# Will this change to a Trainium2 kernel pass its check?

The kernel runs 3 model parts in a row (whispe, codegen350, persimmon) on the 8 cores of one Trainium2 chip. It is written with Tile and Bass and kept as a source tree under src/, which a build step joins into one file. The check builds it, runs it in the instruction-level simulator with the race detector on, and compares the outputs with a reference. The source before the change passes.

## The change

~~~diff
--- a/src/codegen350/mlp.py
+++ b/src/codegen350/mlp.py
@@ -1,5 +1,5 @@
 from src.common.arena import Banks
-from src.common.env import ACT, BF16, P, RANKS
+from src.common.env import ACT, BF16, F32, P, RANKS
 from src.common.mlp import Partial, hidden, total
 from src.codegen350 import config as C
 def _cols(b):
@@ -21,12 +21,11 @@
         x.scatter(x.inbox.parts[self.b][:], self.part[:].rearrange("p s f -> p (s f)"))
 def finish(env, st, y0, b, bank):
     own = slice(b * C.BLOCK, (b + 1) * C.BLOCK)
-    ps, sums = env.arena.norm_bank(bank, "c_sum")
-    total(env, ps, env.exchange.inbox.parts[b][:].rearrange("p r (k i) -> p r k i", i=C.BLOCK), env.consts.ident, [y0[:, :, own]])
+    ps = env.arena.bank(bank, [P, C.KT, C.BLOCK], F32, "c_sum")
+    total(env, ps[:], env.exchange.inbox.parts[b][:].rearrange("p r (k i) -> p r k i", i=C.BLOCK), env.consts.ident, [y0[:, :, own]])
     for ct in range(C.KT):
         env.bias.onto_features("c.b_down", ps[:, ct, :], ct, True)
-    env.nc.vector.tensor_copy(st.y1[:, :, own], ps)
-    return sums
+    env.nc.vector.tensor_copy(st.y1[:, :, own], ps[:])
 def rows_out(env, st, bank):
     nc, y1 = env.nc, env.exchange.inbox.y1
     ps = env.arena.bank(bank, [C.OWN, C.DIM], BF16, "c_rows")
--- a/src/codegen350/norm_in.py
+++ b/src/codegen350/norm_in.py
@@ -1,7 +1,12 @@
+from src.common.env import F32, P
 from src.common.norms import norm_columns
 from src.codegen350 import config as C
-def norm_in(env, st, pool, y0, b, sums):
-    x = y0[:, :, b * C.BLOCK : (b + 1) * C.BLOCK]
-    yield from norm_columns(env, pool, sums, st.h_own[:, b, :, :], x, x, C.EPS)
-    env.exchange.gather(env.exchange.inbox.h[b][:].rearrange("p r k i -> p r (k i)"), st.h_own[:, b, :, :].rearrange("p k i -> p (k i)"))
+def norm_in(env, st, pool, y0, bank):
+    x = y0[:, :, : C.OWN]
+    sums = env.arena.bank(bank, [P, 2, C.OWN], F32, "c_ln")
+    def sent(first):
+        b, box = first // C.BLOCK, env.exchange.inbox
+        env.exchange.gather(box.h[b][:].rearrange("p r k i -> p r (k i)"), st.h_own[:, b, :, :].rearrange("p k i -> p (k i)"))
+    outs = {b * C.BLOCK: st.h_own[:, b, :, :] for b in (1, 0)}
+    yield from norm_columns(env, pool, sums, outs, x, x, C.EPS, sent)
 
--- a/src/common/arena.py
+++ b/src/common/arena.py
@@ -14,13 +14,13 @@
 _W3 = _row(_end(_W2), ("p.w_up", 32768), ("p.w_down", 32768))
 _HID = _row(0, *[(f"w.hid{b}", 2048) for b in BLOCKS])
 _P_ACT = _row(_W1["w.w_o"][0], ("p.hid", 4096), ("p.xn_own", 512), ("p.twice", 1024))
-_IN = _row(_end(_W3), *[(f"in.mix{b}", 512) for b in BLOCKS], *[(f"in.h{b}", 4096) for b in BLOCKS], *[(f"in.parts{b}", 4096) for b in BLOCKS], ("in.cols", 1024))
+_IN = _row(_end(_W3), ("in.mix0", 1024), ("in.mix1", 512), *[(f"in.h{b}", 4096) for b in BLOCKS], *[(f"in.parts{b}", 4096) for b in BLOCKS], ("in.cols", 1024))
 _FRONT = _row(_end(_IN), *[(f"w.x{t}", 2048) for t in range(6)], ("w.q", 1536), ("w.k", 1536), ("w.v", 1536), ("w.h", 12288))
 _SOFT = _row(_end(_IN), *[(f"w.p{i}", 1536) for i in BLOCKS], *[(f"w.pt{i}", 1536) for i in BLOCKS])
 _C_ACT = _row(_end(_IN), ("c.h_own", 1024), ("c.q", 1024), ("c.k", 1024), ("c.v", 1024), ("c.mix", 1024), ("c.hid", 4096),
               *[(f"c.p{i}", 1024) for i in range(2)], *[(f"c.pt{i}", 1024) for i in range(2)], ("c.y1", 1024))
 _PART = _row(_FRONT["w.h"][0], ("part0", 4096), ("part1", 4096), ("w.rows", 2048), ("c.rows", 2048))
-_BACK = _row(_end(_FRONT), *[(f"w.mix{b}", 512) for b in BLOCKS], ("w.x1", 3072), *[(f"w.h2_own{b}", 512) for b in BLOCKS], ("w.y0", 1536), ("w.own", 2048))
+_BACK = _row(_end(_FRONT), ("w.mix0", 1024), ("w.mix1", 512), ("w.x1", 3072), *[(f"w.h2_own{b}", 512) for b in BLOCKS], ("w.y0", 1536), ("w.own", 2048))
 _P_BACK = _row(_end(_FRONT), ("p.x_flat", 1024), ("p.y2", 1024), ("p.pos0", 1024), ("p.pos1", 1024))
 PLAN = {**_W1, **_W2, **_W3, **_HID, **_P_ACT, **_IN, **_FRONT, **_SOFT, **_C_ACT, **_PART, **_BACK, **_P_BACK}
 class Arena:
@@ -36,9 +36,6 @@
         return self.sbuf.tile(list(shape), dtype, name=name.replace(".", "_"), offset=at)
     def bank(self, first, shape, dtype, name):
         return self.psum.tile(list(shape), dtype, name=name, tag=f"bank{first}_{name}", offset=first * BANK)
-    def norm_bank(self, first, name):
-        both = self.bank(first, [128, 320], FLOAT32, name)
-        return both[:, :256].rearrange("p (k i) -> p k i", k=8), both[:, 256:].rearrange("p (j i) -> p j i", j=2)
 class Banks:
     def __init__(self, arena, firsts, name):
         self.arena, self.firsts, self.name, self.n = arena, firsts, name, 0
--- a/src/common/exchange.py
+++ b/src/common/exchange.py
@@ -5,7 +5,7 @@
 class Inbox:
     def __init__(self, env):
         a, nc = env.arena, env.nc
-        self.mix = [a.place(f"in.mix{b}", [P, RANKS, 32], BF16) for b in range(3)]
+        self.mix = [a.place(f"in.mix{g}", [P, RANKS, n], BF16) for g, n in enumerate((64, 32))]
         self.h = [a.place(f"in.h{b}", [P, RANKS, 8, 32], BF16) for b in range(3)]
         self.parts = [a.place(f"in.parts{b}", [P, RANKS, 256], BF16) for b in range(3)]
         self.cols = a.place("in.cols", [P, RANKS, 2, 32], BF16)
--- a/src/common/mlp.py
+++ b/src/common/mlp.py
@@ -34,8 +34,8 @@
             nc.scalar.copy(dst, src)
         else:
             nc.vector.tensor_copy(dst, src)
-def total(env, ps, parts, ident, more=()):
+def total(env, ps, parts, ident, more=(), start=True):
     terms = [parts[:, r, :] for r in range(8)] + list(more)
     for n, term in enumerate(terms):
-        env.nc.tensor.matmul(ps, ident[:], term, start=n == 0, stop=False, skip_group_check=True)
+        env.nc.tensor.matmul(ps, ident[:], term, start=start and n == 0, stop=False, skip_group_check=True)
 
--- a/src/common/norms.py
+++ b/src/common/norms.py
@@ -14,7 +14,7 @@
         env.nc.scalar.activation(out, turned, ACT.Identity, bias=bias, scale=gain)
     else:
         env.nc.vector.tensor_scalar(out, turned, gain, bias, op0=ALU.mult, op1=ALU.add)
-def norm_columns(env, pool, sums, out, x, x_bf16, eps):
+def norm_columns(env, pool, sums, outs, x, x_bf16, eps, sent):
     nc = env.nc
     _, tiles, n = x.shape
     dim = tiles * P
@@ -22,13 +22,17 @@
     for t in range(tiles):
         nc.tensor.matmul(sums[:, 0, :], env.consts.ones[:], x_bf16[:, t, :], start=t == 0, stop=t == tiles - 1)
     yield
-    c = pool.tile(wide, F32, name="lc_c")
+    c = pool.tile(wide, F32, name="lc_c", bufs=1)
     nc.vector.scalar_tensor_tensor(c[:], sums[:, 0, :].unsqueeze(1).broadcast_to(wide), -1.0 / dim, x, op0=ALU.mult, op1=ALU.add)
-    sq = pool.tile(wide, BF16, name="lc_sq")
+    sq = pool.tile(wide, BF16, name="lc_sq", bufs=1)
     nc.scalar.activation(sq[:], c[:], ACT.Square)
     for t in range(tiles):
         nc.tensor.matmul(sums[:, 1, :], env.consts.ones[:], sq[:, t, :], start=t == 0, stop=t == tiles - 1)
     yield
     h = rsqrt(env, pool, sums[:, 1, :], 1.0 / dim, eps)
-    nc.vector.scalar_tensor_tensor(out, c[:], -2.0, h[:].unsqueeze(1).broadcast_to(wide), op0=ALU.mult, op1=ALU.mult)
+    for first, out in outs.items():
+        part = slice(first, first + out.shape[2])
+        scale = h[:, part].unsqueeze(1).broadcast_to(list(out.shape))
+        nc.vector.scalar_tensor_tensor(out, c[:, :, part], -2.0, scale, op0=ALU.mult, op1=ALU.mult)
+        sent(first)
 
--- a/src/common/rsqrt.py
+++ b/src/common/rsqrt.py
@@ -4,8 +4,8 @@
 def rsqrt(env, pool, total, scale, eps):
     nc = env.nc
     shape = list(total.shape)
-    v, g, h, t = (pool.tile(shape, F32, name=f"rs_{n}") for n in "vght")
-    bits = pool.tile(shape, U32, name="rs_bits")
+    v, g, h, t = (pool.tile(shape, F32, name=f"rs_{n}", bufs=1) for n in "vght")
+    bits = pool.tile(shape, U32, name="rs_bits", bufs=1)
     nc.vector.tensor_scalar(v[:], total, scale, eps, op0=ALU.mult, op1=ALU.add)
     nc.vector.tensor_single_scalar(bits[:], v[:].bitcast(U32), 1, op=ALU.logical_shift_right)
     nc.vector.tensor_scalar(bits[:], bits[:], -1.0, float(MAGIC), op0=ALU.mult, op1=ALU.add)
--- a/src/persimmon/norm_in.py
+++ b/src/persimmon/norm_in.py
@@ -1,6 +1,8 @@
+from src.common.env import F32, P
 from src.common.norms import norm_columns
 from src.persimmon import config as C
-def norm_in(env, st, pool, y1, sums):
-    yield from norm_columns(env, pool, sums, st.xn_own[:], y1, y1, C.EPS)
-    env.exchange.gather(env.exchange.inbox.h[2][:].rearrange("p r k i -> p r (k i)"), st.xn_own[:].rearrange("p k i -> p (k i)"))
+def norm_in(env, st, pool, y1, bank):
+    sums = env.arena.bank(bank, [P, 2, C.BLOCK], F32, "p_ln")
+    send = lambda _: env.exchange.gather(env.exchange.inbox.h[2][:].rearrange("p r k i -> p r (k i)"), st.xn_own[:].rearrange("p k i -> p (k i)"))
+    yield from norm_columns(env, pool, sums, {0: st.xn_own[:]}, y1, y1, C.EPS, send)
 
--- a/src/schedule.py
+++ b/src/schedule.py
@@ -65,7 +65,7 @@
     warm(env, 3)
     norm.affine(2)
     project.turned("k", 2)
-    att = w_attention.attention(env, w, pool, (1, 0, 2))
+    att = w_attention.attention(env, w, pool, (2, 3, 0, 1, 4, 5))
     play(att)
     project.values(2)
     project.turned("q", 2)
@@ -73,49 +73,52 @@
 def whispe_attention(env, const, pool, w, att):
     fold = w_setup.fold(env, w, const)
     play((att, 2), fold)
-    for _ in range(5):
+    for _ in range(8):
         play(att, fold)
-    merge = w_merge.merge(env, w, pool, 1)
-    play(att, fold, merge, att, merge, att, merge, (att, 2))
     merge = w_merge.merge(env, w, pool, 0)
-    play(fold, merge, att, merge, att, merge)
+    play(merge, (att, 2), merge, att, merge, att, merge)
     drain(att, fold)
 def whispe_mlp(env, const, pool, w, c, p):
-    weave(chain(w_mlp.up(env, w, 1), w_mlp.down(env, w, 1, part(env, 0))), w_merge.merge(env, w, pool, 2), first=1)
+    warm = env.consts.warm
+    merge = w_merge.merge(env, w, pool, 1)
+    play(merge)
     c_setup.turn(env, c, const, pool)
+    warm(env, 4, 0)
+    fold = c_setup.fold(env, c, const)
+    weave(chain(w_mlp.up(env, w, 1), w_mlp.up(env, w, 0)), merge, every=2)
+    weave(w_mlp.down(env, w, 1, part(env, 0)), fold)
+    weave(w_mlp.down(env, w, 0, part(env, 1)), fold)
     c_setup.place(env, c)
-    fold = c_setup.fold(env, c, const)
-    play(fold)
-    weave(w_mlp.up(env, w, 0), chain(fold))
-    norm = codegen_norm(env, pool, w, c, 1, 6)
-    play((norm, 2))
-    weave(w_mlp.down(env, w, 0, part(env, 1)), norm)
+    finish = w_mlp.Finish(env, w, 0, 6)
+    up = w_mlp.up(env, w, 2)
+    play(up, up)
+    finish.take(1, True)
     p_setup.turn(env, p, const)
-    weave(w_mlp.up(env, w, 2), fold)
+    play(up, up)
+    finish.take(0, False)
+    finish.write()
+    norm = c_norm.norm_in(env, c, pool, w.y0, 7)
+    weave(w_mlp.down(env, w, 2, part(env, 0)), norm)
     drain(fold)
-def codegen_norm(env, pool, w, c, b, bank):
-    sums = w_mlp.finish(env, w, b, bank)
-    yield
-    yield from c_norm.norm_in(env, c, pool, w.y0, b, sums)
 def codegen(env, const, pool, w, c, p):
     project = c_qkv.Project(env, c, pool)
     fold = p_setup.fold(env, p, const)
-    norm = codegen_norm(env, pool, w, c, 0, 7)
-    play((norm, 2))
-    weave(chain(project.run(1), project.queries(1)), norm)
+    drain(project.run(1), project.queries(1))
     weave(c_mlp.up(env, c, 1), fold)
     drain(project.run(0))
     down = [c_mlp.Down(env, c, b, part(env, b)) for b in (0, 1)]
     weave(c_attention.attention(env, c, pool, 1), down[1].mlp())
     drain(down[1].attention())
-    weave(w_mlp.down(env, w, 2, part(env, 0)), fold)
-    sums = c_mlp.finish(env, c, w.y0, 1, 7)
+    drain(fold)
+    last = w_mlp.Finish(env, w, 1, 6)
+    last.take(2, True)
+    last.write()
+    c_mlp.finish(env, c, w.y0, 1, 7)
     p_setup.place(env, p)
     y1 = c.y1[:, :, 32:64]
-    weave(p_norm.norm_in(env, p, pool, y1, sums), project.queries(0))
+    weave(p_norm.norm_in(env, p, pool, y1, 6), project.queries(0))
     p_finish.send_residual(env, p, y1)
-    drain(fold, c_mlp.up(env, c, 0))
-    w_mlp.finish(env, w, 2, 6)
+    drain(c_mlp.up(env, c, 0))
     att = c_attention.attention(env, c, pool, 0)
     play((att, 2))
     weave(p_mlp.up(env, p), att)
--- a/src/whispe/attention.py
+++ b/src/whispe/attention.py
@@ -2,25 +2,26 @@
 from src.common.env import ALU, F32, P
 from src.common.softmax import Pipeline, Unit
 from src.whispe import config as C
-def attention(env, st, pool, blocks):
-    a, nc = env.arena, env.nc
+def attention(env, st, pool, order):
+    a, nc, box = env.arena, env.nc, env.exchange.inbox
     rings = (Ring(a, [f"w.{n}{i}" for i in range(3)]) for n in ("p", "pt"))
-    pipe = Pipeline(env, pool, Banks(a, (0, 2), "w_s"), Banks(a, (4, 5), "w_t"), *rings)
-    units, banks = [], {}
-    for b in blocks:
-        for qt in (2 * b, 2 * b + 1):
-            for h in range(C.HEADS_HERE):
-                units.append(Unit(st.q, st.k, st.v, h, C.HEAD_DIM, qt, C.TOKENS, False, lambda qt=qt: mixed(qt)))
+    pipe = Pipeline(env, pool, Banks(a, (0, 2), "w_s"), Banks(a, (4,), "w_t"), *rings)
+    units, banks, left = [], {}, [4, 2]
+    for qt in order:
+        for h in range(C.HEADS_HERE):
+            units.append(Unit(st.q, st.k, st.v, h, C.HEAD_DIM, qt, C.TOKENS, False, lambda qt=qt: mixed(qt)))
     def mixed(qt):
         if qt not in banks:
             banks[qt] = a.bank(6, [P, P], F32, "w_m")
         return banks[qt]
     def after(u):
-        if u.e.start:
-            b, first = u.qt // 2, u.qt % 2 * 4
-            out, src = st.mix[b][:, first : first + 4, :], mixed(u.qt)[:].rearrange("p (s i) -> p s i", s=4)
-            nc.vector.tensor_scalar(out, src, st.cols.col("b_v"), None, op0=ALU.add)
-            if first:
-                env.exchange.scatter(env.exchange.inbox.mix[b][:], st.mix[b][:].rearrange("p s i -> p (s i)"))
+        if u.e.start == 0:
+            return
+        g, b, first = u.qt // 4, u.qt // 2 % 2, u.qt % 2 * 4
+        out, src = st.mix[g][:, first : first + 4, b * C.BLOCK : (b + 1) * C.BLOCK], mixed(u.qt)[:].rearrange("p (s i) -> p s i", s=4)
+        nc.vector.tensor_scalar(out, src, st.cols.col("b_v"), None, op0=ALU.add)
+        left[g] -= 1
+        if not left[g]:
+            env.exchange.scatter(box.mix[g][:], st.mix[g][:].rearrange("p s i -> p (s i)"))
     return pipe.run(units, after, {-1: 3, 0: 5, 1: 2, 2: 2, **{i: 1 for i in range(3, 12)}})
 
--- a/src/whispe/config.py
+++ b/src/whispe/config.py
@@ -5,6 +5,7 @@
 BLOCK, BLOCKS = 32, 3
 SPAN = 256
 OWN = BLOCK * BLOCKS
+GROUPS = ((0, 64), (64, 96))
 KT = DIM // 128
 HT = HIDDEN // 8 // 128
 TT = TOKENS // 128
--- a/src/whispe/merge.py
+++ b/src/whispe/merge.py
@@ -1,19 +1,27 @@
-from src.common.env import BF16, P
+from src.common.env import BF16, F32, P
 from src.common.norms import norm_columns
 from src.whispe import config as C
-def merge(env, st, pool, b):
+def merge(env, st, pool, g):
     nc, box = env.nc, env.exchange.inbox
-    own = slice(b * C.BLOCK, (b + 1) * C.BLOCK)
-    y, sums = env.arena.norm_bank(7, "w_y")
+    first, last = C.GROUPS[g]
+    own = slice(first, last)
+    y = env.arena.bank(7, [P, C.KT, last - first], F32, "w_y")
     for ct in range(C.KT):
-        cols = slice(ct * P, (ct + 1) * P)
-        nc.tensor.matmul(y[:, ct, :], st.own[:, cols], env.consts.ident[: C.OWN, own], start=True, stop=False, skip_group_check=True)
+        nc.tensor.matmul(y[:, ct, :], st.own[:, ct * P : (ct + 1) * P], env.consts.ident[: C.OWN, own], start=ct == 0, stop=False, skip_group_check=True)
+    for ct in range(C.KT):
         env.bias.onto_features("w.b_o", y[:, ct, :], ct, False)
+    yield
+    for ct in range(C.KT):
         for r in range(C.KT):
-            nc.tensor.matmul(y[:, ct, :], st.w_o[:, r, cols], box.mix[b][:, r, :], start=False, stop=r == C.KT - 1, skip_group_check=True)
-    near = pool.tile([P, C.KT, C.BLOCK], BF16, name="x1_near")
-    nc.vector.tensor_copy(near[:], y)
-    nc.scalar.copy(st.x1[:, :, own], y)
-    yield from norm_columns(env, pool, sums, st.h2_own[b][:], st.x1[:, :, own], near[:], C.EPS)
-    env.exchange.gather(box.h[b][:].rearrange("p r k i -> p r (k i)"), st.h2_own[b][:].rearrange("p k i -> p (k i)"))
+            nc.tensor.matmul(y[:, ct, :], st.w_o[:, r, ct * P : (ct + 1) * P], box.mix[g][:, r, :], start=False, stop=r == C.KT - 1, skip_group_check=True)
+    near = pool.tile([P, C.KT, last - first], BF16, name="x1_near", bufs=1)
+    nc.vector.tensor_copy(near[:], y[:])
+    nc.scalar.copy(st.x1[:, :, own], y[:])
+    sums = env.arena.bank(5, [P, 2, last - first], F32, "w_ln")
+    blocks = {f - first: f // C.BLOCK for f in range(first, last, C.BLOCK)}
+    outs = {f: st.h2_own[b][:] for f, b in reversed(blocks.items())}
+    def sent(f):
+        b = blocks[f]
+        env.exchange.gather(box.h[b][:].rearrange("p r k i -> p r (k i)"), st.h2_own[b][:].rearrange("p k i -> p (k i)"))
+    yield from norm_columns(env, pool, sums, outs, st.x1[:, :, own], near[:], C.EPS, sent)
 
--- a/src/whispe/mlp.py
+++ b/src/whispe/mlp.py
@@ -10,14 +10,20 @@
     terms = [(st.w_down[:, ht, :], st.hid[b][:, ht, :]) for ht in range(C.HT)]
     yield from Partial(env, Banks(env.arena, banks, "w_dn"), part, C.KT, ("dve", "act")).add(terms, True, True)
     env.exchange.scatter(env.exchange.inbox.parts[b][:], part[:].rearrange("p s f -> p (s f)"))
-def finish(env, st, b, bank):
-    own = slice(b * C.BLOCK, (b + 1) * C.BLOCK)
-    ps, sums = env.arena.norm_bank(bank, "w_sum")
-    total(env, ps.rearrange("p k i -> p (k i)"), env.exchange.inbox.parts[b], env.consts.ident)
-    for ct in range(C.KT):
-        env.bias.onto_features("w.b_down", ps[:, ct, :], ct, True)
-    env.nc.vector.tensor_tensor(st.y0[:, :, own], ps, st.x1[:, :, own], op=ALU.add)
-    return sums
+class Finish:
+    def __init__(self, env, st, g, bank):
+        self.env, self.st = env, st
+        self.first, self.last = C.GROUPS[g]
+        self.ps = env.arena.bank(bank, [P, C.KT, self.last - self.first], F32, "w_sum")
+    def take(self, b, start):
+        at = b * C.BLOCK - self.first
+        parts = self.env.exchange.inbox.parts[b][:].rearrange("p r (k i) -> p r k i", i=C.BLOCK)
+        total(self.env, self.ps[:, :, at : at + C.BLOCK], parts, self.env.consts.ident, start=start)
+    def write(self):
+        own = slice(self.first, self.last)
+        for ct in range(C.KT):
+            self.env.bias.onto_features("w.b_down", self.ps[:, ct, :], ct, True)
+        self.env.nc.vector.tensor_tensor(self.st.y0[:, :, own], self.ps[:], self.st.x1[:, :, own], op=ALU.add)
 def rows_out(env, st, bank):
     nc, y0 = env.nc, env.exchange.inbox.y0
     ps = env.arena.bank(bank, [C.OWN, C.DIM], BF16, "w_rows")
--- a/src/whispe/setup.py
+++ b/src/whispe/setup.py
@@ -35,7 +35,7 @@
     st.h = a.place("w.h", [P, C.KT, C.TOKENS], BF16)
     st.q, st.k = (a.place(f"w.{n}", [P, C.TOKENS], BF16) for n in "qk")
     st.v = a.place("w.v", [P, C.TT, P], BF16)
-    st.mix = [a.place(f"w.mix{b}", [P, RANKS, C.BLOCK], BF16) for b in blocks]
+    st.mix = [a.place(f"w.mix{g}", [P, RANKS, b - a0], BF16) for g, (a0, b) in enumerate(C.GROUPS)]
     st.x1 = a.place("w.x1", [P, C.KT, C.OWN], F32)
     st.h2_own = [a.place(f"w.h2_own{b}", [P, C.KT, C.BLOCK], BF16) for b in blocks]
     st.y0 = a.place("w.y0", [P, C.KT, C.OWN], BF16)
~~~

## Review

The diff changes the _IN and _BACK rows of src/common/arena.py, widening in.mix0 and w.mix0 to 1024 bytes and dropping the third mix. The question: which regions lie over which offsets, and how do place and bank register tiles that share bytes or a PSUM bank?

~~~text
$ cat -n src/common/arena.py | sed -n '1,60p'
1	from concourse import mybir
2	BANK, FLOAT32 = 2048, mybir.dt.float32
3	BLOCKS = range(3)
4	def _row(base, *items):
5	    out = {}
6	    for name, size in items:
7	        out[name] = (base, size)
8	        base += size
9	    return out
10	def _end(row):
11	    return max(a + n for a, n in row.values())
12	_W1 = _row(0, ("w.w_k", 2048), ("w.w_q", 2048), ("w.w_v", 2048), ("w.w_o", 16384), ("w.w_up", 8192), ("w.w_down", 8192))
13	_W2 = _row(_end(_W1), ("c.w_kqv", 6144), ("c.w_o", 2048), ("c.w_up", 8192), ("c.w_down", 8192))
14	_W3 = _row(_end(_W2), ("p.w_up", 32768), ("p.w_down", 32768))
15	_HID = _row(0, *[(f"w.hid{b}", 2048) for b in BLOCKS])
16	_P_ACT = _row(_W1["w.w_o"][0], ("p.hid", 4096), ("p.xn_own", 512), ("p.twice", 1024))
17	_IN = _row(_end(_W3), *[(f"in.mix{b}", 512) for b in BLOCKS], *[(f"in.h{b}", 4096) for b in BLOCKS], *[(f"in.parts{b}", 4096) for b in BLOCKS], ("in.cols", 1024))
18	_FRONT = _row(_end(_IN), *[(f"w.x{t}", 2048) for t in range(6)], ("w.q", 1536), ("w.k", 1536), ("w.v", 1536), ("w.h", 12288))
19	_SOFT = _row(_end(_IN), *[(f"w.p{i}", 1536) for i in BLOCKS], *[(f"w.pt{i}", 1536) for i in BLOCKS])
20	_C_ACT = _row(_end(_IN), ("c.h_own", 1024), ("c.q", 1024), ("c.k", 1024), ("c.v", 1024), ("c.mix", 1024), ("c.hid", 4096),
21	              *[(f"c.p{i}", 1024) for i in range(2)], *[(f"c.pt{i}", 1024) for i in range(2)], ("c.y1", 1024))
22	_PART = _row(_FRONT["w.h"][0], ("part0", 4096), ("part1", 4096), ("w.rows", 2048), ("c.rows", 2048))
23	_BACK = _row(_end(_FRONT), *[(f"w.mix{b}", 512) for b in BLOCKS], ("w.x1", 3072), *[(f"w.h2_own{b}", 512) for b in BLOCKS], ("w.y0", 1536), ("w.own", 2048))
24	_P_BACK = _row(_end(_FRONT), ("p.x_flat", 1024), ("p.y2", 1024), ("p.pos0", 1024), ("p.pos1", 1024))
25	PLAN = {**_W1, **_W2, **_W3, **_HID, **_P_ACT, **_IN, **_FRONT, **_SOFT, **_C_ACT, **_PART, **_BACK, **_P_BACK}
26	class Arena:
27	    def __init__(self, env, stack):
28	        self.sbuf = stack.enter_context(env.tc.tile_pool(name="arena", bufs=1))
29	        self.psum = stack.enter_context(env.tc.psum_pool(name="banks", bufs=1))
30	    def place(self, name, shape, dtype):
31	        at, size = PLAN[name]
32	        n = {"bfloat16": 2, "float32": 4}[dtype.name]
33	        for d in shape[1:]:
34	            n *= d
35	        assert n <= size, (name, n, size)
36	        return self.sbuf.tile(list(shape), dtype, name=name.replace(".", "_"), offset=at)
37	    def bank(self, first, shape, dtype, name):
38	        return self.psum.tile(list(shape), dtype, name=name, tag=f"bank{first}_{name}", offset=first * BANK)
39	    def norm_bank(self, first, name):
40	        both = self.bank(first, [128, 320], FLOAT32, name)
41	        return both[:, :256].rearrange("p (k i) -> p k i", k=8), both[:, 256:].rearrange("p (j i) -> p j i", j=2)
42	class Banks:
43	    def __init__(self, arena, firsts, name):
44	        self.arena, self.firsts, self.name, self.n = arena, firsts, name, 0
45	    def next(self):
46	        return self.firsts[self.n % len(self.firsts)]
47	    def take(self, shape, dtype):
48	        first = self.next()
49	        self.n += 1
50	        return self.arena.bank(first, shape, dtype, self.name)
51	class Ring:
52	    def __init__(self, arena, names):
53	        self.arena, self.names, self.n = arena, names, 0
54	    def take(self, shape, dtype):
55	        self.n += 1
56	        return self.arena.place(self.names[(self.n - 1) % len(self.names)], shape, dtype)
~~~

arena.py answers the layout: _P_BACK begins at the base of _BACK, so p tiles share bytes with w.mix0, w.mix1 and w.x1, and bank pins tiles at first * 2048. The diff moves merges, folds and Finish in src/schedule.py. The question: in which order do the calls stand before and around the hunks?

~~~text
$ cat -n src/schedule.py | sed -n '1,80p'
1	from src.codegen350 import attention as c_attention
2	from src.codegen350 import mlp as c_mlp
3	from src.codegen350 import norm_in as c_norm
4	from src.codegen350 import qkv as c_qkv
5	from src.codegen350 import setup as c_setup
6	from src.common.env import BF16, P, RANKS
7	from src.common.exchange import Exchange
8	from src.common.order import chain, drain, play, weave
9	from src.common.stream import Stream
10	from src.common.vectors import BiasRows
11	from src.persimmon import finish as p_finish
12	from src.persimmon import mlp as p_mlp
13	from src.persimmon import norm_in as p_norm
14	from src.persimmon import setup as p_setup
15	from src.whispe import attention as w_attention
16	from src.whispe import merge as w_merge
17	from src.whispe import mlp as w_mlp
18	from src.whispe import norm_in as w_norm
19	from src.whispe import qkv as w_qkv
20	from src.whispe import setup as w_setup
21	def run(env, stack, const, pool):
22	    env.stream, env.bias = Stream(env), BiasRows(env, const, 1024)
23	    w, c, p = w_setup.load(env, const), c_setup.load_small(env, const), p_setup.load_small(env, const)
24	    c_setup.load(env, c)
25	    p_setup.load(env, p)
26	    env.exchange = Exchange(env, stack, 24)
27	    w_setup.place(env, w)
28	    with env.tc.manual_schedule():
29	        env.consts.warm(env, 26)
30	        att = whispe_front(env, const, pool, w)
31	        w_setup.place_hidden(env, w)
32	        whispe_attention(env, const, pool, w, att)
33	        whispe_mlp(env, const, pool, w, c, p)
34	        codegen(env, const, pool, w, c, p)
35	        persimmon(env, w, c, p)
36	def part(env, n):
37	    return env.arena.place(f"part{n % 2}", [P, RANKS, 256], BF16)
38	def whispe_front(env, const, pool, w):
39	    norm, project, warm = w_norm.NormIn(env, w, pool), w_qkv.Project(env, w), env.consts.warm
40	    w_setup.turn_gains(env, w, const)
41	    norm.moments(0)
42	    norm.normalize(0)
43	    norm.moments(1)
44	    norm.normalize(1)
45	    for tt in (2, 3, 4):
46	        norm.moments(tt)
47	    norm.turn(0, 2)
48	    warm(env, 2)
49	    norm.affine(0)
50	    w_setup.turn(env, w, const)
51	    norm.normalize(2)
52	    norm.normalize(3)
53	    norm.moments(5)
54	    project.turned("k", 0)
55	    project.turned("q", 0)
56	    project.values(0)
57	    norm.turn(1, 2)
58	    norm.affine(1)
59	    norm.normalize(4)
60	    norm.normalize(5)
61	    project.turned("k", 1)
62	    project.turned("q", 1)
63	    project.values(1)
64	    norm.turn(2, 2)
65	    warm(env, 3)
66	    norm.affine(2)
67	    project.turned("k", 2)
68	    att = w_attention.attention(env, w, pool, (1, 0, 2))
69	    play(att)
70	    project.values(2)
71	    project.turned("q", 2)
72	    return att
73	def whispe_attention(env, const, pool, w, att):
74	    fold = w_setup.fold(env, w, const)
75	    play((att, 2), fold)
76	    for _ in range(5):
77	        play(att, fold)
78	    merge = w_merge.merge(env, w, pool, 1)
79	    play(att, fold, merge, att, merge, att, merge, (att, 2))
80	    merge = w_merge.merge(env, w, pool, 0)
~~~

The schedule places merge 1, fold and attention as the old order has them, and passes 24 to Exchange at line 26; the lines past 80 stay unprinted. The diff changes the inbox.mix shapes in src/common/exchange.py. The question: how are scatter and gather numbered, and does a count, byte size or receiver depend on the number or the order of exchanges?

~~~text
$ cat -n src/common/exchange.py | sed -n '1,80p'
1	from concourse import mybir
2	from concourse.libnrt import PhysicalAddress, get_dma_mask_from_physical, logical_to_physical_core_id
3	from src.common.env import BF16, P, RANKS
4	GROUPS = [list(range(RANKS))]
5	class Inbox:
6	    def __init__(self, env):
7	        a, nc = env.arena, env.nc
8	        self.mix = [a.place(f"in.mix{b}", [P, RANKS, 32], BF16) for b in range(3)]
9	        self.h = [a.place(f"in.h{b}", [P, RANKS, 8, 32], BF16) for b in range(3)]
10	        self.parts = [a.place(f"in.parts{b}", [P, RANKS, 256], BF16) for b in range(3)]
11	        self.cols = a.place("in.cols", [P, RANKS, 2, 32], BF16)
12	        self.y0 = nc.dram_tensor("y0_all", [768, 1024], BF16)
13	        self.y1 = nc.dram_tensor("y1_all", [512, 1024], BF16)
14	    def all(self):
15	        return [*self.mix, *self.h, *self.parts, self.cols, self.y0, self.y1]
16	class Exchange:
17	    def __init__(self, env, stack, sems):
18	        self.env, self.inbox, self.used = env, Inbox(env), 0
19	        self.cc = stack.enter_context(env.tc.collective(replica_groups=GROUPS, shared_outs=[t[:] for t in self.inbox.all()], sems=sems))
20	    def _slot(self):
21	        self.used += 1
22	        return self.cc.sems[self.used - 1]
23	    def gather(self, every, mine):
24	        slot = self._slot()
25	        inc = self.cc.remote_dma_broadcast_einops(every, mine, remote_sem=slot, repeat="R p f -> S p R f")
26	        self.cc.wait_inc(slot, inc, acquire=[every])
27	    def scatter(self, every, mine):
28	        slot = self._slot()
29	        inc = self.cc.remote_dma_broadcast_einops(every, mine, remote_sem=slot, rearrange="R p (S f) -> S p R f")
30	        self.cc.wait_inc(slot, inc, acquire=[every])
31	    def to_zero(self, whole, slot_of, mine, store):
32	        sem = self._slot()
33	        for arm in self.arms(mybir.EngineType.Pool):
34	            rank = arm.logical % RANKS
35	            me, zero = (logical_to_physical_core_id(x, arm.node_id_4, trn_type="TRN2") for x in (arm.logical, arm.logical - rank))
36	            to = PhysicalAddress.from_phys(zero)
37	            self.cc.remote_dma(slot_of(rank), mine, remote_sem=sem, pid=to.pnc, routing_id=to.rid, dma_engine_mask=get_dma_mask_from_physical(me, zero))
38	            if rank == 0:
39	                self.cc.wait_inc(sem, arrivals(), acquire=[whole])
40	        for arm in self.arms(mybir.EngineType.SP):
41	            if arm.logical % RANKS == 0:
42	                store()
43	    def arms(self, engine):
44	        return self.env.tc.SwitchCoreId([engine], n=256)
45	def arrivals():
46	    phys = [logical_to_physical_core_id(x, 0, trn_type="TRN2") for x in range(RANKS)]
47	    return sum(bin(get_dma_mask_from_physical(p, phys[0])).count("1") for p in phys)
~~~

exchange.py answers: each exchange takes the next of 24 semaphores; gather and scatter pass wait_inc the increment that their own send returns, while in to_zero only rank 0 waits, for the count from arrivals(), so dropping exchanges reuses none. The diff passes every=2 to weave and splits merges with play. The question: do play, weave and drain run the generators to their ends, or can a norm or merge remain unfinished?

~~~text
$ cat -n src/common/order.py | sed -n '1,50p'
1	def play(*line):
2	    for item in line:
3	        stage, n = item if isinstance(item, tuple) else (item, 1)
4	        for _ in range(n):
5	            if hasattr(stage, "__next__"):
6	                next(stage, None)
7	            else:
8	                stage()
9	def drain(*stages):
10	    for stage in stages:
11	        for _ in stage:
12	            pass
13	def chain(*stages):
14	    for stage in stages:
15	        if hasattr(stage, "__next__"):
16	            yield from stage
17	        else:
18	            made = stage()
19	            if hasattr(made, "__next__"):
20	                yield from made
21	            else:
22	                yield
23	def weave(main, *others, every=1, first=0):
24	    rest = chain(*others)
25	    for n, _ in enumerate(main):
26	        if n >= first and (n - first) % every == every - 1:
27	            next(rest, None)
28	    drain(rest)
~~~

The schedule lines past 80 are still unprinted, and the last hunk of src/schedule.py ends at the persimmon weave. The question: what do the rest of codegen and the persimmon function call, in which order and with which banks and inbox parts?

~~~text
$ cat -n src/schedule.py | sed -n '80,150p'
80	    merge = w_merge.merge(env, w, pool, 0)
81	    play(fold, merge, att, merge, att, merge)
82	    drain(att, fold)
83	def whispe_mlp(env, const, pool, w, c, p):
84	    weave(chain(w_mlp.up(env, w, 1), w_mlp.down(env, w, 1, part(env, 0))), w_merge.merge(env, w, pool, 2), first=1)
85	    c_setup.turn(env, c, const, pool)
86	    c_setup.place(env, c)
87	    fold = c_setup.fold(env, c, const)
88	    play(fold)
89	    weave(w_mlp.up(env, w, 0), chain(fold))
90	    norm = codegen_norm(env, pool, w, c, 1, 6)
91	    play((norm, 2))
92	    weave(w_mlp.down(env, w, 0, part(env, 1)), norm)
93	    p_setup.turn(env, p, const)
94	    weave(w_mlp.up(env, w, 2), fold)
95	    drain(fold)
96	def codegen_norm(env, pool, w, c, b, bank):
97	    sums = w_mlp.finish(env, w, b, bank)
98	    yield
99	    yield from c_norm.norm_in(env, c, pool, w.y0, b, sums)
100	def codegen(env, const, pool, w, c, p):
101	    project = c_qkv.Project(env, c, pool)
102	    fold = p_setup.fold(env, p, const)
103	    norm = codegen_norm(env, pool, w, c, 0, 7)
104	    play((norm, 2))
105	    weave(chain(project.run(1), project.queries(1)), norm)
106	    weave(c_mlp.up(env, c, 1), fold)
107	    drain(project.run(0))
108	    down = [c_mlp.Down(env, c, b, part(env, b)) for b in (0, 1)]
109	    weave(c_attention.attention(env, c, pool, 1), down[1].mlp())
110	    drain(down[1].attention())
111	    weave(w_mlp.down(env, w, 2, part(env, 0)), fold)
112	    sums = c_mlp.finish(env, c, w.y0, 1, 7)
113	    p_setup.place(env, p)
114	    y1 = c.y1[:, :, 32:64]
115	    weave(p_norm.norm_in(env, p, pool, y1, sums), project.queries(0))
116	    p_finish.send_residual(env, p, y1)
117	    drain(fold, c_mlp.up(env, c, 0))
118	    w_mlp.finish(env, w, 2, 6)
119	    att = c_attention.attention(env, c, pool, 0)
120	    play((att, 2))
121	    weave(p_mlp.up(env, p), att)
122	    w_mlp.rows_out(env, w, 0)
123	    drain(down[0].mlp(), down[0].attention())
124	def persimmon(env, w, c, p):
125	    p_finish.take_residual(env, p)
126	    drain(p_mlp.down(env, p, 0))
127	    c_mlp.finish(env, c, w.y0, 0, 6)
128	    c_mlp.rows_out(env, c, 7)
129	    drain(p_mlp.down(env, p, 1))
130	    p_finish.finish(env, p, 0, 2)
131	    p_finish.finish(env, p, 1, 3)
~~~

weave drains its other stages at order.py line 28, so the merge at schedule.py line 84 and the codegen norm complete before the next statement. The diff moves c_setup.place behind c_setup.fold and two whispe downs. The question: what do turn, fold and place in src/codegen350/setup.py allocate and touch, and does fold depend on a tile that place makes?

~~~text
$ cat -n src/codegen350/setup.py | sed -n '1,75p'
1	from src.common.consts import make_pair_swap
2	from src.common.env import ALU, BF16, F32, P
3	from src.common.fold import fold_bias, fold_gain
4	from src.common.vectors import load_rows, turn_rows
5	from src.codegen350 import config as C
6	class State:
7	    pass
8	def load_small(env, const):
9	    st = State()
10	    w = lambda n: env.ins["codegen350_" + n]
11	    sec = env.stream.section("codegen_small")
12	    st.rows, st.spans = load_rows(const, sec, {k: w(k) for k in ("g_a", "b_a", "b_up")}, "c", None)
13	    env.bias.add_load(sec, "c.b_down", w("b_down"), None)
14	    st.tables = {}
15	    for n in ("cos", "sin"):
16	        st.tables[n] = const.tile([P, C.TT, C.ROTATED // 2], BF16, name=f"{n}_rows")
17	        sec.add(st.tables[n], st.tables[n][:], w(n).rearrange("(t p) j -> p t j", p=P), None)
18	    sec.issue()
19	    return st
20	def load(env, st):
21	    w = lambda n: env.ins["codegen350_" + n]
22	    sec = env.stream.section("codegen")
23	    st.w_kqv = env.arena.place("c.w_kqv", [P, C.KT, 3 * P], BF16)
24	    src = lambda n: w(n).rearrange("(t p) n -> p t n", p=P)
25	    sec.group(st.w_kqv, [(st.w_kqv[:, :, n * P : (n + 1) * P], src(f"w_{x}")) for n, x in enumerate("kqv")])
26	    for n, pieces in (("w_up", 4), ("w_o", 1), ("w_down", 4)):
27	        setattr(st, n, sec.weight(f"c.{n}", w(n), pieces))
28	    sec.issue(depth=3)
29	def turn(env, st, const, pool):
30	    nc = env.nc
31	    st.cols = turn_rows(env, const, env.arena.bank(7, [P, 128], BF16, "cols"), st.rows, st.spans, "c")
32	    for (name, rows), rest in zip(st.tables.items(), (1.0, 0.0)):
33	        wide = pool.tile([P, C.TT, P], BF16, name="table_wide", bufs=1)
34	        nc.gpsimd.memset(wide[:], rest)
35	        for h in range(C.HEADS_HERE):
36	            pair = wide[:, :, h * C.HEAD_DIM : h * C.HEAD_DIM + C.ROTATED].rearrange("p t (j two) -> p t j two", two=2)
37	            for two in range(2):
38	                nc.gpsimd.tensor_copy(pair[:, :, :, two], rows[:])
39	        turned = env.arena.bank(7, [P, C.TT, P], BF16, "table")
40	        for t in range(C.TT):
41	            nc.tensor.transpose(turned[:, t, :], wide[:, t, :], env.consts.ident[:])
42	        table = const.tile([P, C.TOKENS], BF16, name=f"c_{name}")
43	        nc.vector.tensor_copy(table[:], turned[:].rearrange("p t q -> p (t q)"))
44	        setattr(st, name, table)
45	    st.swap = make_pair_swap(env, const, env.consts.ident, C.HEADS_HERE, C.HEAD_DIM, C.ROTATED)
46	def fold(env, st, const):
47	    ps = env.arena.bank(7, [P, 3 + C.HT], F32, "fold")
48	    fold_bias(env, ps[:, :3], st.w_kqv, st.cols.exact("b_a"))
49	    fold_bias(env, ps[:, 3:], st.w_up, st.cols.exact("b_a"))
50	    st.bias = const.tile([P, 3 + C.HT], F32, name="c_bias")
51	    env.nc.vector.tensor_copy(st.bias[:, :3], ps[:, :3])
52	    env.nc.vector.tensor_scalar(st.bias[:, 1:2], ps[:, 1:2], C.SCALE, None, op0=ALU.mult)
53	    env.nc.vector.tensor_tensor(st.bias[:, 3:], ps[:, 3:], st.cols.col("b_up"), op=ALU.add)
54	    yield
55	    yield from fold_gain(env, st.w_kqv, st.cols.col("g_a"))
56	    yield from fold_gain(env, st.w_up, st.cols.col("g_a"))
57	def place(env, st):
58	    a = env.arena
59	    st.h_own = a.place("c.h_own", [P, C.BLOCKS, C.KT, C.BLOCK], BF16)
60	    st.q, st.k, st.mix = (a.place(f"c.{n}", [P, C.TOKENS], BF16) for n in ("q", "k", "mix"))
61	    st.v = a.place("c.v", [P, C.TT, P], BF16)
62	    st.hid = a.place("c.hid", [P, C.HT, C.TOKENS], BF16)
63	    st.y1 = a.place("c.y1", [P, C.KT, C.OWN], BF16)
~~~

The diff has p_setup.turn before Finish.take(0) and p_setup.place behind last.write, where src/common/arena.py puts p tiles over w.mix and w.x1. The question: which p tiles does src/persimmon/setup.py place in that call, and do turn and fold use the PSUM banks the new merge and Finish tiles hold?

~~~text
$ cat -n src/persimmon/setup.py | sed -n '1,60p'
1	from src.common.env import ALU, BF16, F32, P
2	from src.common.fold import fold_bias, fold_twice
3	from src.common.vectors import load_rows, turn_rows
4	from src.persimmon import config as C
5	class State:
6	    pass
7	def load_small(env, const):
8	    st = State()
9	    w = lambda n: env.ins["persimmon_" + n]
10	    sec = env.stream.section("persimmon_small")
11	    st.rows, st.spans = load_rows(const, sec, {k: w(k) for k in ("g_m", "b_m", "b_up")}, "p", None)
12	    env.bias.add_load(sec, "p.b_down", w("b_down"), None)
13	    sec.issue()
14	    return st
15	def load(env, st):
16	    w = lambda n: env.ins["persimmon_" + n]
17	    sec = env.stream.section("persimmon")
18	    for n in ("w_up", "w_down"):
19	        setattr(st, n, sec.weight(f"p.{n}", w(n), 16 if n == "w_up" else 8))
20	    sec.issue(depth=2)
21	def turn(env, st, const):
22	    st.cols = turn_rows(env, const, env.arena.bank(7, [P, 128], BF16, "cols"), st.rows, st.spans, "p")
23	def fold(env, st, const):
24	    ps = env.arena.bank(7, [P, C.HT], F32, "fold")
25	    fold_bias(env, ps, st.w_up, st.cols.exact("b_m"))
26	    st.b_up = const.tile([P, C.HT], F32, name="p_b_up")
27	    env.nc.vector.tensor_tensor(st.b_up[:], ps[:], st.cols.col("b_up"), op=ALU.add)
28	    yield
29	    yield from fold_twice(env, st.w_up, st.cols.col("g_m"))
30	def place(env, st):
31	    a = env.arena
32	    st.hid = a.place("p.hid", [P, C.HT, C.TOKENS], BF16)
33	    st.xn_own = a.place("p.xn_own", [P, C.KH, C.BLOCK], BF16)
34	    st.twice = a.place("p.twice", [P, 2, C.KH, C.BLOCK], BF16)
35	    st.x_flat = a.place("p.x_flat", [P, 2, C.TOKENS], BF16)
36	    st.y2 = a.place("p.y2", [P, C.TT, C.COLS], BF16)
~~~

place in codegen350/setup.py allocates tiles fold never touches; turn takes bank 7 (lines 31, 39), the bank where merge 1 has opened w_y before its products. Other hazards: start flags per bank, bank 6 in Finish, p.x_flat over w.mix. The question: where does Tile treat a new tile whose fixed offset overlaps a live one?

~~~text
$ grep -rnE 'overlap|deadlock|Deadlock|released|zero_region|pending_zero|start_flag' lib/concourse
(library or docs, not printed)
~~~

The lines from tile_scheduler.py (126 to 146) show that something parked for good raises a DeadlockException, unless the on_deadlock hook itself raises, and that the text lists slot waits if there are any; the treatment of overlapping offsets is not shown. The question: do the pages in docs/ say what a tile placed by offset over a live tile waits for?

~~~text
$ grep -rnE 'offset=|overlapping tile|same bytes|pinned|start=(True|False)|start flag|[Dd]eadlock' docs
(library or docs, not printed)
~~~

The question: which calls to bank or Banks take bank 7 or bank 5, and which of them stand between the opening of w_y in merge 1 and its remaining products?

~~~text
$ grep -rnE '\.bank\(|Banks\(|def turn_rows|def make_pair_swap|def warm' src
src/common/arena.py:40:        both = self.bank(first, [128, 320], FLOAT32, name)
src/common/arena.py:50:        return self.arena.bank(first, shape, dtype, self.name)
src/common/consts.py:17:    def warm(self, env, n, bank=7):
src/common/consts.py:18:        ps = env.arena.bank(bank, [P, 512], F32, "warm") if n else None
src/common/consts.py:21:def make_pair_swap(env, pool, ident, heads, head_dim, rotated):
src/common/vectors.py:21:def turn_rows(env, pool, bank, rows, spans, name):
src/whispe/norm_in.py:9:        self.banks = Banks(env.arena, range(4), "turn")
src/whispe/mlp.py:8:    return hidden(env, Banks(env.arena, banks, "w_up"), st.w_up, lambda kt: env.exchange.inbox.h[b][:, :, kt, :], C.HT, gelu)
src/whispe/mlp.py:11:    yield from Partial(env, Banks(env.arena, banks, "w_dn"), part, C.KT, ("dve", "act")).add(terms, True, True)
src/whispe/mlp.py:23:    ps = env.arena.bank(bank, [C.OWN, C.DIM], BF16, "w_rows")
src/whispe/setup.py:45:    ps = env.arena.bank(7, [P, C.HT], F32, "fold")
src/whispe/setup.py:56:    st.cols = turn_rows(env, const, env.arena.bank(7, [P, 128], BF16, "cols"), st.rows, st.spans, "w")
src/whispe/attention.py:8:    pipe = Pipeline(env, pool, Banks(a, (0, 2), "w_s"), Banks(a, (4, 5), "w_t"), *rings)
src/whispe/attention.py:16:            banks[qt] = a.bank(6, [P, P], F32, "w_m")
src/whispe/qkv.py:7:        self.banks = Banks(env.arena, (4, 5, 6, 7), "qkv")
src/persimmon/mlp.py:11:    return hidden(env, Banks(env.arena, (4, 5, 6), "p_up"), st.w_up[:, : C.KH, :], lambda kt: env.exchange.inbox.h[2][:, :, kt, :], C.HT, square_relu)
src/persimmon/mlp.py:14:    banks = Banks(env.arena, (4, 5, 0, 1), "p_dn")
src/persimmon/setup.py:22:    st.cols = turn_rows(env, const, env.arena.bank(7, [P, 128], BF16, "cols"), st.rows, st.spans, "p")
src/persimmon/setup.py:24:    ps = env.arena.bank(7, [P, C.HT], F32, "fold")
src/persimmon/finish.py:12:    ps = env.arena.bank(bank, [P, C.COLS], F32, "p_sum")
src/codegen350/mlp.py:10:    return hidden(env, Banks(env.arena, (0, 1), "c_up"), st.w_up, lambda kt: env.exchange.inbox.h[b][:, :, kt, :], C.HT, gelu)
src/codegen350/mlp.py:14:        self.sum = Partial(env, Banks(env.arena, (4, 5, 6, 7), "c_dn"), part, C.KT, ("dve", "act"))
src/codegen350/mlp.py:32:    ps = env.arena.bank(bank, [C.OWN, C.DIM], BF16, "c_rows")
src/codegen350/setup.py:31:    st.cols = turn_rows(env, const, env.arena.bank(7, [P, 128], BF16, "cols"), st.rows, st.spans, "c")
src/codegen350/setup.py:39:        turned = env.arena.bank(7, [P, C.TT, P], BF16, "table")
src/codegen350/setup.py:47:    ps = env.arena.bank(7, [P, 3 + C.HT], F32, "fold")
src/codegen350/attention.py:8:    pipe = Pipeline(env, pool, Banks(a, (0, 1), "c_s"), Banks(a, (2,), "c_t"), *rings)
src/codegen350/attention.py:9:    both = a.bank(3, [P, 2, P], F32, "c_m")
src/codegen350/qkv.py:7:        self.banks = Banks(env.arena, (0, 1), "c_qkv")
src/codegen350/qkv.py:19:        swapped = self.env.arena.bank(2, [P, C.SPAN], F32, "c_rot")
src/codegen350/qkv.py:27:        turned = self.env.arena.bank(3, [P, 2, P], BF16, "c_v")
~~~

The greps answer: c turn_rows and table take bank 7 between the two halves of merge 1. The docs hits point to programming-models/02-tile.md line 48 and to line 206 (manual order). The question: does a first write to an overlapping tile wait for the last use of w_y, even a use that comes later in program order?

~~~text
$ cat -n docs/trainium-docs/programming-models/02-tile.md | sed -n '46,66p'
(library or docs, not printed)
~~~

The Tile offset page stands at 02-tile.md lines 46 to 66. The other side of the bank 7 hazard is what c_setup.turn writes first, through turn_rows, a name from src/codegen350/setup.py line 31. The question: which engine writes that bank tile first in src/common/vectors.py, and how does onto_features write to w_y?

~~~text
$ cat -n src/common/vectors.py | sed -n '1,70p'
1	from src.common.env import BF16, F32, P
2	class Columns:
3	    def __init__(self, tile, exact, spans):
4	        self.tile, self.bf16, self.spans = tile, exact, spans
5	    def col(self, name, t=None):
6	        a, b = self.spans[name]
7	        return self.tile[:, a:b] if t is None else self.tile[:, a + t : a + t + 1]
8	    def exact(self, name):
9	        a, b = self.spans[name]
10	        return self.bf16[:, a:b]
11	def load_rows(pool, section, vectors, name, queue):
12	    spans, at = {}, 0
13	    for key, ap in vectors.items():
14	        n = ap.shape[0] // P
15	        spans[key] = (at, at + n)
16	        at += n
17	    assert at <= P, (name, at)
18	    rows = pool.tile([at, P], BF16, name=f"{name}_rows")
19	    section.group(rows, [(rows[spans[k][0] : spans[k][1], :], ap.rearrange("(n p) -> n p", p=P)) for k, ap in vectors.items()], queue)
20	    return rows, spans
21	def turn_rows(env, pool, bank, rows, spans, name):
22	    at = rows.shape[0]
23	    env.nc.tensor.transpose(bank[:, :at], rows[:], env.consts.ident[:at, :at])
24	    tile, exact = (pool.tile([P, at], d, name=f"{name}_cols{d.name}") for d in (F32, BF16))
25	    env.nc.vector.tensor_copy(tile[:], bank[:, :at])
26	    env.nc.vector.tensor_copy(exact[:], bank[:, :at])
27	    return Columns(tile, exact, spans)
28	class BiasRows:
29	    def __init__(self, env, pool, width):
30	        self.env, self.tile, self.at = env, pool.tile([97, width], BF16, name="bias_rows"), {}
31	    def add_load(self, section, name, ap, queue):
32	        at = self.at[name] = 32 * len(self.at), ap.shape[0]
33	        section.group(self.tile, [(self.tile[at[0] : at[0] + 1, : at[1]], ap.rearrange("(o n) -> o n", o=1))], queue)
34	    def onto_features(self, name, ps, t, stop):
35	        at, _ = self.at[name]
36	        ones = self.env.consts.ones[at : at + 1, : ps.shape[1]]
37	        self.env.nc.tensor.matmul(ps, self.tile[at : at + 1, t * P : (t + 1) * P], ones, start=False, stop=stop, skip_group_check=True)
38	    def onto_tokens(self, name, ps, stop):
39	        at, n = self.at[name]
40	        self.env.nc.tensor.matmul(ps, self.env.consts.ones[at : at + 1, :], self.tile[at : at + 1, :n], start=False, stop=stop, skip_group_check=True)
~~~

The page answers the question: a tile's first write waits for the last use of tiles written earlier on its bytes. vectors.py line 23 shows a PE transpose as that first write, and lines 35 to 37 a PE matmul into w_y. The banks of whispe mlp.up and down stay unread. The question: does the build refuse this order?

## Verdict

1. The change splits whispe merge with a yield after the identity and b_o matmuls. whispe_mlp plays merge 1 once, calls c_setup.turn, and resumes merge only in the next weave.
2. The old whispe_mlp finished its merge in the weave at schedule.py:84 (order.py:28 drains it) before c_setup.turn at line 85.
3. Now w_y, in bank 7, has been written by PE when c_setup.turn takes bank 7 for cols (codegen350/setup.py:31). arena.py:38 places both at 7 * 2048, so they share bytes.
4. The first write to cols is the PE transpose at vectors.py:23. Tile makes it wait for the last use of w_y, according to the Tile offsets page. The remaining w_y matmuls, near copy and x1 copy come later in the written order, and schedule.py:28 fixes that order on PE. The transpose waits for PE work standing behind it, a cycle. table (line 39) and warm's default bank 7 would meet the same wait; warm(env, 4, 0) uses bank 0.
5. c.h_own placement after fold is harmless: fold (setup.py:46-56) uses no tile of place. in.mix and w.mix keep 1536 bytes each. Exchange takes a fresh semaphore per call, so dropping exchanges shares none.
6. Open, weighed lower: start flags in Finish and merge, p.x_flat over w.mix, and the unread banks of w_mlp.up and down. The cycle stops the build before any run.

Forecast: deadlock.

## The check

~~~text
tile_stack_whispe_codegen350_persimmon.py: 32 modules, 1135 lines
E   concourse.bass_interp.DeadlockException: Deadlock detected!
E   Tile cols_1197 (needed by I-1198, InstMatmult from src/common/vectors.py:23) is waiting for a slot of tag 'bank7_cols' of pool 'banks' (bufs=1); live tiles on the bytes of that tag's free slots: w_y_1180.
E   Tile table_wide_1216 (needed by I-1217, InstMemset from src/codegen350/setup.py:34) is waiting for a slot of tag 'table_wide' (without tag= or offset=, a tile's tag is its name) of pool 'scratch' (bufs=1); all of that tag's slots are held by table_wide_1203.
E   If the tiles on a line above must be live at the same time, raise bufs= for their tag or give some of them another tag.
E   If tiles on the same bytes must be live at the same time, give one of them other bytes, for example with offset= or a larger ring window.
Core 0 deadlocked waiting for tile slot cols_1197 (space=PSUM, bytes=262144, tag=Some("bank7_cols_banks_105")) in I-1198
Core 0 deadlocked waiting for tile slot table_wide_1216 (space=SB, bytes=131072, tag=Some("table_wide_scratch_111")) in I-1217
(cores stuck: [0]; every core's waits and its program are in check.log)
1 failed
~~~

## Finding the cause

The output names w_y_1180 as the live tile on bank 7 that cols_1197 waits for, as the verdict predicted. The source now holds the change. The question: which banks do whispe up and down take while w_y (bank 7), w_ln (bank 5) or the Finish tile (bank 6) is live?

~~~text
$ cat -n src/whispe/mlp.py | sed -n '1,40p'
1	from src.common.arena import Banks
2	from src.common.env import ACT, ALU, BF16, F32, P, RANKS
3	from src.common.mlp import Partial, hidden, total
4	from src.whispe import config as C
5	def up(env, st, b, banks=(0, 1)):
6	    def gelu(t, ps):
7	        env.nc.scalar.activation(st.hid[b][:, t, :], ps, ACT.Gelu_apprx_tanh, bias=st.b_up[:, t : t + 1])
8	    return hidden(env, Banks(env.arena, banks, "w_up"), st.w_up, lambda kt: env.exchange.inbox.h[b][:, :, kt, :], C.HT, gelu)
9	def down(env, st, b, part, banks=(2, 3, 4, 5)):
10	    terms = [(st.w_down[:, ht, :], st.hid[b][:, ht, :]) for ht in range(C.HT)]
11	    yield from Partial(env, Banks(env.arena, banks, "w_dn"), part, C.KT, ("dve", "act")).add(terms, True, True)
12	    env.exchange.scatter(env.exchange.inbox.parts[b][:], part[:].rearrange("p s f -> p (s f)"))
13	class Finish:
14	    def __init__(self, env, st, g, bank):
15	        self.env, self.st = env, st
16	        self.first, self.last = C.GROUPS[g]
17	        self.ps = env.arena.bank(bank, [P, C.KT, self.last - self.first], F32, "w_sum")
18	    def take(self, b, start):
19	        at = b * C.BLOCK - self.first
20	        parts = self.env.exchange.inbox.parts[b][:].rearrange("p r (k i) -> p r k i", i=C.BLOCK)
21	        total(self.env, self.ps[:, :, at : at + C.BLOCK], parts, self.env.consts.ident, start=start)
22	    def write(self):
23	        own = slice(self.first, self.last)
24	        for ct in range(C.KT):
25	            self.env.bias.onto_features("w.b_down", self.ps[:, ct, :], ct, True)
26	        self.env.nc.vector.tensor_tensor(self.st.y0[:, :, own], self.ps[:], self.st.x1[:, :, own], op=ALU.add)
27	def rows_out(env, st, bank):
28	    nc, y0 = env.nc, env.exchange.inbox.y0
29	    ps = env.arena.bank(bank, [C.OWN, C.DIM], BF16, "w_rows")
30	    for kt in range(C.KT):
31	        nc.tensor.transpose(ps[:, kt * P : (kt + 1) * P], st.y0[:, kt, :], env.consts.ident[:])
32	    rows = env.arena.place("w.rows", [C.OWN, C.DIM], BF16)
33	    nc.scalar.copy(rows[:], ps[:])
34	    by_core = y0[:, :].rearrange("(b r i) n -> r b i n", r=RANKS, i=C.BLOCK)
35	    env.exchange.to_zero(y0[:, :], lambda r: by_core[r], rows[:], lambda: nc.sync.dma_start(env.outs[0][:, :], y0[:, :]))
~~~

The order that sets off the wait stands in whispe_mlp of src/schedule.py. The question: in the changed text, where do merge 1, c_setup.turn, fold, Finish and p_setup.turn stand?

~~~text
$ cat -n src/schedule.py | sed -n '73,135p'
73	def whispe_attention(env, const, pool, w, att):
74	    fold = w_setup.fold(env, w, const)
75	    play((att, 2), fold)
76	    for _ in range(8):
77	        play(att, fold)
78	    merge = w_merge.merge(env, w, pool, 0)
79	    play(merge, (att, 2), merge, att, merge, att, merge)
80	    drain(att, fold)
81	def whispe_mlp(env, const, pool, w, c, p):
82	    warm = env.consts.warm
83	    merge = w_merge.merge(env, w, pool, 1)
84	    play(merge)
85	    c_setup.turn(env, c, const, pool)
86	    warm(env, 4, 0)
87	    fold = c_setup.fold(env, c, const)
88	    weave(chain(w_mlp.up(env, w, 1), w_mlp.up(env, w, 0)), merge, every=2)
89	    weave(w_mlp.down(env, w, 1, part(env, 0)), fold)
90	    weave(w_mlp.down(env, w, 0, part(env, 1)), fold)
91	    c_setup.place(env, c)
92	    finish = w_mlp.Finish(env, w, 0, 6)
93	    up = w_mlp.up(env, w, 2)
94	    play(up, up)
95	    finish.take(1, True)
96	    p_setup.turn(env, p, const)
97	    play(up, up)
98	    finish.take(0, False)
99	    finish.write()
100	    norm = c_norm.norm_in(env, c, pool, w.y0, 7)
101	    weave(w_mlp.down(env, w, 2, part(env, 0)), norm)
102	    drain(fold)
103	def codegen(env, const, pool, w, c, p):
104	    project = c_qkv.Project(env, c, pool)
105	    fold = p_setup.fold(env, p, const)
106	    drain(project.run(1), project.queries(1))
107	    weave(c_mlp.up(env, c, 1), fold)
108	    drain(project.run(0))
109	    down = [c_mlp.Down(env, c, b, part(env, b)) for b in (0, 1)]
110	    weave(c_attention.attention(env, c, pool, 1), down[1].mlp())
111	    drain(down[1].attention())
112	    drain(fold)
113	    last = w_mlp.Finish(env, w, 1, 6)
114	    last.take(2, True)
115	    last.write()
116	    c_mlp.finish(env, c, w.y0, 1, 7)
117	    p_setup.place(env, p)
118	    y1 = c.y1[:, :, 32:64]
119	    weave(p_norm.norm_in(env, p, pool, y1, 6), project.queries(0))
120	    p_finish.send_residual(env, p, y1)
121	    drain(c_mlp.up(env, c, 0))
122	    att = c_attention.attention(env, c, pool, 0)
123	    play((att, 2))
124	    weave(p_mlp.up(env, p), att)
125	    w_mlp.rows_out(env, w, 0)
126	    drain(down[0].mlp(), down[0].attention())
127	def persimmon(env, w, c, p):
128	    p_finish.take_residual(env, p)
129	    drain(p_mlp.down(env, p, 0))
130	    c_mlp.finish(env, c, w.y0, 0, 6)
131	    c_mlp.rows_out(env, c, 7)
132	    drain(p_mlp.down(env, p, 1))
133	    p_finish.finish(env, p, 0, 2)
134	    p_finish.finish(env, p, 1, 3)
~~~

The generators in src/whispe/mlp.py rest on hidden and Partial, imported from src/common/mlp.py at line 3 of src/whispe/mlp.py. The question: where does hidden take its bank and yield, so that each up stage played between Finish.take lines can be placed on a bank?

~~~text
$ cat -n src/common/mlp.py | sed -n '1,45p'
1	from src.common.env import F32, P
2	SPAN, BLOCK = 256, 32
3	def hidden(env, banks, w, src, tiles, evacuate):
4	    nc = env.nc
5	    k_tiles = w.shape[1]
6	    for t in range(tiles):
7	        ps = banks.take([P, SPAN], F32)
8	        for kt in range(k_tiles):
9	            nc.tensor.matmul(ps[:], w[:, kt, t * P : (t + 1) * P], src(kt), start=kt == 0, stop=kt == k_tiles - 1)
10	        evacuate(t, ps[:])
11	        yield
12	class Partial:
13	    def __init__(self, env, banks, part, tiles, engines):
14	        self.env, self.part, self.tiles, self.engines = env, part, tiles, engines
15	        self.banks, self.open = banks, {}
16	    def add(self, terms, first, last):
17	        nc = self.env.nc
18	        for pair in range(self.tiles // 2):
19	            ps = self.open.get(pair) or self.banks.take([P, 2, SPAN], F32)
20	            self.open[pair] = ps
21	            for j in range(2):
22	                out = slice((2 * pair + j) * P, (2 * pair + j + 1) * P)
23	                for n, (w, src) in enumerate(terms):
24	                    start = first and n == 0 and j == 0
25	                    nc.tensor.matmul(ps[:, j, :], w[:, out], src, start=start, stop=last and n == len(terms) - 1, skip_group_check=True)
26	            if last:
27	                self._evacuate(pair, ps)
28	            yield
29	    def _evacuate(self, pair, ps):
30	        nc = self.env.nc
31	        dst = self.part[:, :, 2 * pair * BLOCK : (2 * pair + 2) * BLOCK].rearrange("p s (j i) -> p j s i", j=2)
32	        src = ps[:].rearrange("p j (s i) -> p j s i", i=BLOCK)
33	        if self.engines[pair % len(self.engines)] == "act":
34	            nc.scalar.copy(dst, src)
35	        else:
36	            nc.vector.tensor_copy(dst, src)
37	def total(env, ps, parts, ident, more=(), start=True):
38	    terms = [parts[:, r, :] for r in range(8)] + list(more)
39	    for n, term in enumerate(terms):
40	        env.nc.tensor.matmul(ps, ident[:], term, start=start and n == 0, stop=False, skip_group_check=True)
~~~

The three files answer the bank questions: up takes banks 0 and 1, down takes 2 to 5, Finish takes 6, and hidden yields per tile, so these do not take bank 7. Merge line 84 and turn line 85 of schedule.py do. The question: does the kernel build and pass with turn ahead of the merge?

The message names cols_1197, written by the PE transpose at src/common/vectors.py:23, waiting for tag bank7_cols while w_y_1180 is live on its bytes. In the changed whispe_mlp, play(merge) at src/schedule.py:84 runs merge 1 to its new first yield, after the identity and b_o matmuls have written w_y in bank 7. Line 85 then calls c_setup.turn, which takes bank 7 for cols. The transpose must wait for the last use of w_y, but the w_o matmuls that belong to w_y are emitted in the weave at line 88, behind the transpose on PE under the manual order. Before the change, merge was drained before turn. The yield added to merge, with play(merge) placed before turn, set it off. The table_wide wait follows from the transposes that cannot run.

~~~diff
--- a/src/schedule.py
+++ b/src/schedule.py
@@ -80,9 +80,9 @@
     drain(att, fold)
 def whispe_mlp(env, const, pool, w, c, p):
     warm = env.consts.warm
+    c_setup.turn(env, c, const, pool)
     merge = w_merge.merge(env, w, pool, 1)
     play(merge)
-    c_setup.turn(env, c, const, pool)
     warm(env, 4, 0)
     fold = c_setup.fold(env, c, const)
     weave(chain(w_mlp.up(env, w, 1), w_mlp.up(env, w, 0)), merge, every=2)
~~~

The build should complete, since cols and table have had their last use before w_y takes bank 7, and the up stages during the merge use banks 0 and 1. The 8-core run then likely ends without a race and the outputs likely match the reference.

~~~text
tile_stack_whispe_codegen350_persimmon.py: 32 modules, 1135 lines
Relative error of output 0 in the simulator: 3.471e-03
Relative error of output 1 in the simulator: 5.088e-03
Relative error of output 2 in the simulator: 5.969e-03
1 passed
~~~

The fix was run again with one part left out at a time (lines of the changed kernel):
- src/schedule.py:83: needed; without it: E   AttributeError: 'codegen350_setup__State' object has no attribute 'cols'
- src/schedule.py:85: needed; without it: E   concourse.bass_interp.DeadlockException: Deadlock detected!

## Why

In src/whispe/merge.py the change adds a yield after the identity and b_o matmuls have written w_y in bank 7. In src/schedule.py, whispe_mlp played merge 1 to that yield and then called c_setup.turn, whose PE transpose (src/common/vectors.py:23) writes cols in bank 7. The transpose waited for w_y, whose remaining matmuls stood behind it in the manual order; the build's message names cols_1197 and w_y_1180. Moving c_setup.turn ahead of merge 1 passed. With the old call at line 85 left in as well, the deadlock returned.

In whispe_mlp, opening merge 1's bank 7 tile before c_setup.turn and completing it afterwards failed, while the source before the change, which finished its merges before c_setup.turn, and the fix, which ran c_setup.turn before merge 1, both passed.

Read before the verdict: src/common/arena.py:1-60, src/schedule.py:1-80, src/common/exchange.py:1-80, src/common/order.py:1-50, src/schedule.py:80-150, src/codegen350/setup.py:1-75, src/persimmon/setup.py:1-60, docs/trainium-docs/programming-models/02-tile.md:46-66, src/common/vectors.py:1-70.
